# Will this change to a Trainium2 kernel pass its check?

The kernel runs 3 model parts in a row (switch, bloom560, glmedge) on the 8 cores of one Trainium2 chip. It is written with Tile and Bass and kept as a source tree under src/, which a build step joins into one file. The check builds it, runs it in the instruction-level simulator with the race detector on, and compares the outputs with a reference. The source before the change passes.

## The change

~~~diff
--- a/src/bloom560/prepare.py
+++ b/src/bloom560/prepare.py
@@ -2,7 +2,6 @@
 from src.common import columns
 from src.common.arena import BF
 from src.common.kernel import ACTF, ALU
-from src.common.warm import warm
 def zero(k):
     a, g = k.a, k.nc.gpsimd
     for tile in (a.gx2, a.bx2):
@@ -43,11 +42,10 @@
 def biases(k):
     nc, a, v, pe, dve = k.nc, k.a, k.nc.vector, k.pe, k.dve
     pe.wait(v, pe(columns.turn(k, a.bank(7))))
-    warm(k, 3, 4)
     cols = dve(v.tensor_copy(a.cols[:], a.bank(7).bitcast(BF)[:, 0 : columns.NT]))
     dve.wait(nc.tensor, cols)
+    pad(k)
     for m in range(3):
-        warm(k, 3, 2)
         out = a.bank(7)[:, m : m + 1]
         for t in range(KIN):
             nc.tensor.matmul(out, a.wraw2[:, m, t, :], a.ba2[:, t : t + 1], start=t == 0, stop=False)
--- a/src/bloom560/sections.py
+++ b/src/bloom560/sections.py
@@ -13,25 +13,24 @@
         k, "bloom_norm",
         pe="ps comb back_in ident z2 zeros",
         act="ps zeros y0b mv2 z2t",
-        dve="ps y0b st2 mv2 z2 qa2 qb2 v2",
+        dve="ps y0b st2 mv2 z2",
     ):
         touch(k, pe="comb", act="z2t", dve="y0b z2")
         k.act.wait(k.nc.scalar, k.act(k.nc.scalar.activation(k.a.y0b[:, 767:768], k.a.zeros[:, 0:1], ACTF.Copy)))
         front.norm(k, *combine.combine(k))
         finished(k, k.dve, "z2t")
-        prepare.pad(k)
 def attend(k):
     with section(
         k, "bloom_attention",
         pe="ps ident vrows wraw2 ba2 wext2 bx2 wqkv2 zall2_0 zall2_1 vt2 qa2 qb2 k2 p2 pt2 v2 nat2 zeros",
         act="ps zeros bias2 qa2 vt2 v2 s2 negm2 p2 pt2 mix2",
-        dve="ps cols bias2 qb2 k2 alibi2 negm2 s2 pt2 rec2 nat2 mix2",
+        dve="ps cols bias2 qa2 qb2 k2 v2 alibi2 negm2 s2 pt2 rec2 nat2 mix2",
         pool="strip3",
     ):
         glm_front.constants(k)
         touch(k, pe="wqkv2", act="qa2 vt2 v2 p2", dve="k2 qb2 s2 mix2")
         biases = prepare.biases(k)
-        warm(k, 3, 9)
+        warm(k, 3, 10)
         rest(k, "z2t")
         load.load_up(k, (6,))
         k.dve.wait(k.nc.sync, biases)
@@ -52,7 +51,7 @@
         rest(k, "mix2")
         late = load.load_down(k, range(4, 8))
         outproj.begin(k)
-        warm(k, 2, 7)
+        warm(k, 2, 4)
         ticks = outproj.project(k)
         k.pe.wait(nc.sync, ticks[-1])
         loaded = glm_load.load_gate_up(k) | {"g": gain}
--- a/src/common/softmax.py
+++ b/src/common/softmax.py
@@ -1,5 +1,6 @@
 from src.common.arena import BF
 from src.common.kernel import ACTF, ALU
+from src.common.warm import warm
 COLUMNS = (slice(0, 65), slice(65, 130))
 def spread(half, i, n, turned):
     if n == 4:
@@ -128,11 +129,14 @@
         self.mix(n - 3)
         self.turn(n - 1, slice(1, 2))
         self.copy(n - 1)
+        warm(self.k, 1, 1)
         self.send(n - 8, 4)
         self.mix(n - 2)
         self.normalize(n - 4, 3)
         self.mix(n - 1)
+        warm(self.k, 1, 2)
         self.send(n - 4, 3, on_act=True)
         self.normalize(n - 1, 1)
         self.send(n - 1, 1)
+        warm(self.k, 1, 5)
 
--- a/src/glmedge/sections.py
+++ b/src/glmedge/sections.py
@@ -1,5 +1,4 @@
 from src.common.order import finished, section
-from src.common.stream import rest
 from src.common.warm import touch, warm
 from src.glmedge import mlp
 def feed(k):
@@ -12,7 +11,7 @@
         k.nc.scalar.preload_act_table_set("silu_and_others")
         touched = touch(k, pe="w3g own3 y1b", act="x4 gate3 part3_0", spare=4)
         mlp.residual(k)
-        warm(k, 3, 11)
+        warm(k, 3, 5)
         turned = mlp.turn(k)
         k.pe.wait(k.nc.sync, k.pe.n)
         warm(k, 3, 3)
@@ -24,6 +23,5 @@
         mlp.add_up(k, 0)
         finished(k, k.act, "y2_0")
         finished(k, k.dve, "y2_0")
-        mlp.add_up(k, 1)
-        rest(k, "part3_1")
+        k.pe.wait(k.nc.sync, mlp.add_up(k, 1))
 
--- a/src/schedule.py
+++ b/src/schedule.py
@@ -27,9 +27,9 @@
         exchange(k, [(a.x4n[:], a.z4[1:32:2, :])], repeat="R j f -> S (R j) f")
         y1.send()
         glm.feed(k)
-        on_rank0(k, lambda: y0.store(range(4)))
+        on_rank0(k, lambda: (y0.store(range(4)), y1.own(), y1.store(range(2))))
         exchange(k, [(a.parts3_0[:], a.part3_0[:]), (a.parts3_1[:], a.part3_1[:])], rearrange="R (S j) f -> S (R j) f", sizes=dict(j=16))
         glm.finish(k)
-        on_rank0(k, lambda: (y1.own(), y1.store(range(4))))
+        on_rank0(k, lambda: y1.store(range(2, 4)))
         blocks_to_rank0(k, [(a.y2_0, a.y2all_0, slice(0, 1024)), (a.y2_1, a.y2all_1, slice(1024, 2048))], k.outs[2])
 
--- a/src/switch/sections.py
+++ b/src/switch/sections.py
@@ -89,7 +89,6 @@
         k.pool.wait(nc.scalar, zeros)
         k.pool.wait(nc.tensor, late)
         attention.Attention(k, x, ones, {0: [*keys, (k.dve, own)], 1: [(k.act, first_v)]}).run()
-        warm(k, 0, 4)
 def dispatch(k):
     a = k.a
     with section(
~~~

## Review

The diff moves the call of pad from the norm section into biases in src/bloom560/prepare.py and drops two warm calls there. From that hunk: what does pad write, on which engine, and with which waits?

~~~text
$ cat -n src/bloom560/prepare.py | sed -n '1,75p'
1	from src.bloom560.config import BIG, KIN
2	from src.common import columns
3	from src.common.arena import BF
4	from src.common.kernel import ACTF, ALU
5	from src.common.warm import warm
6	def zero(k):
7	    a, g = k.a, k.nc.gpsimd
8	    for tile in (a.gx2, a.bx2):
9	        g.memset(tile[:], 0.0)
10	    return k.pool(g.memset(a.wext2[:, :, 4:6, :], 0.0))
11	def pad(k):
12	    a, v = k.a, k.nc.vector
13	    v.memset(a.qa2[64:128, :], 0.0)
14	    v.memset(a.qb2[0:64, :], 0.0)
15	    k.dve(v.memset(a.v2[:, :, :, 64:65], 1.0))
16	def alongside(k):
17	    a, g, v, s, pool, dve, act = k.a, k.nc.gpsimd, k.nc.vector, k.nc.scalar, k.pool, k.dve, k.act
18	    ints = a.alibi2[:, 1, :].bitcast(a.counti.dtype)
19	    pool.wait(v, pool(g.iota(ints, pattern=[[1, 1024]], base=-896, channel_multiplier=-1)))
20	    dve.wait(v, dve(v.tensor_scalar_mul(a.alibi2[:, 0, :], ints, a.slope2[:, 0:1])))
21	    yield
22	    scaled = dve(v.tensor_scalar_mul(a.alibi2[:, 1, :], ints, a.slope2[:, 1:2]))
23	    yield
24	    dve.wait(g, scaled)
25	    for h in range(2):
26	        out = a.alibi2[:, h, :]
27	        last = g.affine_select(out=out, in_=out, pattern=[[-1, 1024]], compare_op=ALU.is_ge, fill=-BIG, base=896, channel_multiplier=1)
28	    pool(last)
29	    for f, b in ((a.ga2f, a.ga2), (a.gx2f, a.gx2), (a.gm2f, a.gm2)):
30	        v.tensor_copy(f[:], b[:])
31	    cast = dve(v.tensor_copy(a.bm2f[:], a.bm2[:]))
32	    dve.wait(s, cast)
33	    dve.wait(v, cast)
34	    scaled = None
35	    for t in range(KIN + 1):
36	        if scaled is not None:
37	            act.wait(v, scaled)
38	            out = a.wqkv2[0:43, t - 1, :, :]
39	            dve(v.scalar_tensor_tensor(out, a.wext2[0:43, :, t - 1, :], a.gx2f[0:43, t - 1 : t], out, op0=ALU.mult, op1=ALU.add))
40	        if t < KIN:
41	            scaled = act(s.activation(a.wqkv2[:, t, :, :], a.wraw2[:, :, t, :], ACTF.Copy, scale=a.ga2f[:, t : t + 1]))
42	        yield
43	def biases(k):
44	    nc, a, v, pe, dve = k.nc, k.a, k.nc.vector, k.pe, k.dve
45	    pe.wait(v, pe(columns.turn(k, a.bank(7))))
46	    warm(k, 3, 4)
47	    cols = dve(v.tensor_copy(a.cols[:], a.bank(7).bitcast(BF)[:, 0 : columns.NT]))
48	    dve.wait(nc.tensor, cols)
49	    for m in range(3):
50	        warm(k, 3, 2)
51	        out = a.bank(7)[:, m : m + 1]
52	        for t in range(KIN):
53	            nc.tensor.matmul(out, a.wraw2[:, m, t, :], a.ba2[:, t : t + 1], start=t == 0, stop=False)
54	        for t in range(KIN):
55	            last = nc.tensor.matmul(out, a.wext2[0:43, m, t, :], a.bx2[0:43, t : t + 1], start=False, stop=t == KIN - 1)
56	    pe.wait(v, pe(last))
57	    dve.wait(v, cols)
58	    at = columns.AT["bloom560_b_q"]
59	    dve.wait(v, dve(v.tensor_tensor(a.bias2[:, 0:3], a.bank(7)[:, 0:3], a.cols[:, at : at + 3], op=ALU.add)))
60	    return dve(v.tensor_scalar(a.bias2[:, 3:4], a.bias2[:, 0:1], 0.125, None, op0=ALU.mult))
~~~

pad issues three vector memsets on qa2, qb2 and v2 and ticks k.dve only at the last; in biases it would stand after the cols copy. From the diff hunks in src/bloom560/sections.py: what orders those memsets against touch, and which waits surround biases?

~~~text
$ cat -n src/bloom560/sections.py | sed -n '1,75p'
1	from src.bloom560 import attention, front, load, mlp, outproj, prepare
2	from src.common.kernel import ACTF
3	from src.common.norm import LN_EXP
4	from src.common.order import finished, section
5	from src.common.stream import rest
6	from src.common.warm import touch, warm
7	from src.glmedge import front as glm_front
8	from src.glmedge import load as glm_load
9	from src.glmedge import mlp as glm_mlp
10	from src.switch import combine
11	def begin(k):
12	    with section(
13	        k, "bloom_norm",
14	        pe="ps comb back_in ident z2 zeros",
15	        act="ps zeros y0b mv2 z2t",
16	        dve="ps y0b st2 mv2 z2 qa2 qb2 v2",
17	    ):
18	        touch(k, pe="comb", act="z2t", dve="y0b z2")
19	        k.act.wait(k.nc.scalar, k.act(k.nc.scalar.activation(k.a.y0b[:, 767:768], k.a.zeros[:, 0:1], ACTF.Copy)))
20	        front.norm(k, *combine.combine(k))
21	        finished(k, k.dve, "z2t")
22	        prepare.pad(k)
23	def attend(k):
24	    with section(
25	        k, "bloom_attention",
26	        pe="ps ident vrows wraw2 ba2 wext2 bx2 wqkv2 zall2_0 zall2_1 vt2 qa2 qb2 k2 p2 pt2 v2 nat2 zeros",
27	        act="ps zeros bias2 qa2 vt2 v2 s2 negm2 p2 pt2 mix2",
28	        dve="ps cols bias2 qb2 k2 alibi2 negm2 s2 pt2 rec2 nat2 mix2",
29	        pool="strip3",
30	    ):
31	        glm_front.constants(k)
32	        touch(k, pe="wqkv2", act="qa2 vt2 v2 p2", dve="k2 qb2 s2 mix2")
33	        biases = prepare.biases(k)
34	        warm(k, 3, 9)
35	        rest(k, "z2t")
36	        load.load_up(k, (6,))
37	        k.dve.wait(k.nc.sync, biases)
38	        load.load_up(k, (2, 7))
39	        load.load_row_biases(k)
40	        load.load_down(k, range(4))
41	        attention.attention(k, biases)
42	def feed(k):
43	    nc = k.nc
44	    with section(
45	        k, "bloom_mlp",
46	        pe="ps zeros ones brow2 ident y0b got2 wo2 z3 h3t hid2 y1b " + " ".join(f"wd2_{i}" for i in range(8)),
47	        act="ps zeros mv2 shift2 z3 h3t gm2f bm2f hid2 cols r3 gate3",
48	        dve="g3 g3f w3u",
49	    ):
50	        gain = glm_load.load_gain(k)
51	        touch(k, pe="wo2 wu2_0 wu2_3 wu2_6 wu2_2 wu2_7 wd2_0 wd2_1", act="hid2", dve="z3 h3t")
52	        rest(k, "mix2")
53	        late = load.load_down(k, range(4, 8))
54	        outproj.begin(k)
55	        warm(k, 2, 7)
56	        ticks = outproj.project(k)
57	        k.pe.wait(nc.sync, ticks[-1])
58	        loaded = glm_load.load_gate_up(k) | {"g": gain}
59	        ready = outproj.norm(k, ticks)
60	        glm_front.own_rows(k)
61	        finished(k, k.dve, "own3")
62	        gelu = mlp.up(k, ready)
63	        finished(k, k.pe, *(f"wu2_{i}" for i in range(8)))
64	        k.pe.wait(nc.sync, k.pe.n)
65	        glm_load.load_down(k)
66	        nc.scalar.preload_act_table_set(LN_EXP)
67	        glm_mlp.fold(k, loaded, "gate", range(8))
68	        done = mlp.down(k, gelu, late)
69	        warm(k, 3, 10)
70	        glm_front.scale(k, glm_front.round_rows(k, done))
71	        finished(k, k.dve, *"ps st2 mv2 shift2 z3 h3t gm2f bm2f junk3 r3 strip3 w3g z4".split())
72	        glm_mlp.fold(k, loaded, "up", range(8))
~~~

Those lines show no wait added: pad's tick now follows touch in bloom_attention. Hazard one: PE in attention.attention, called at line 41, may read qa2, qb2 or v2 before the memsets. Does src/bloom560/attention.py make PE wait on a later k.dve tick before reading each?

~~~text
$ cat -n src/bloom560/attention.py | sed -n '1,80p'
1	from src.bloom560.qkv import K, Q, TURNED, V, Projection
2	from src.common.softmax import Units, spread
3	class Attention(Units):
4	    order = [(0, range(0, 4)), (1, range(0, 4)), (0, range(4, 8)), (1, range(7, 3, -1))]
5	    units = [(h, i, 128 * i + 128) for h, tiles in order for i in tiles]
6	    on_dve = (1, 3, 5, 7, 9, 11, 13)
7	    def __init__(self, k, projections):
8	        super().__init__(k)
9	        a, self.projections = k.a, projections
10	        self.key, self.v = a.k2, a.v2
11	        self.s, self.p, self.pt, self.nat, self.negm, self.rec, self.back = a.s2, a.p2, a.pt2, a.nat2, a.negm2, a.rec2, a.ident
12	    def wait_for(self, c, *what):
13	        for m in what:
14	            for counter, tick in self.projections[c].ticks[m]:
15	                counter.wait(self.k.nc.tensor, tick)
16	    def score(self, u):
17	        if u % 8 == 0:
18	            self.wait_for(u // 8, Q, K)
19	        if u == 8:
20	            self.wait_for(1, TURNED)
21	        super().score(u)
22	    def turn(self, u, *only):
23	        if u == 1:
24	            self.wait_for(0, V)
25	        super().turn(u, *only)
26	    def mix(self, u):
27	        if u % 8 == 0:
28	            self.wait_for(u // 8, TURNED)
29	        super().mix(u)
30	    def q(self, head, tile):
31	        return (self.k.a.qb2 if head else self.k.a.qa2)[:, 128 * tile : 128 * tile + 128]
32	    def bias(self, head, tile, n):
33	        return self.k.a.alibi2[:, head, 1024 - n : 1024]
34	    def weights(self, p, j):
35	        return p[:, 128 * j : 128 * j + 128]
36	    def sent(self, g, i, n, turned, on_act):
37	        return spread(self.k.a.mix2[64 * (g % 2) : 64 * (g % 2) + 64, :, 64 * (g // 2) : 64 * (g // 2) + 64], i, n, turned)
38	def attention(k, biases):
39	    k.dve.wait(k.nc.scalar, biases)
40	    k.dve.wait(k.nc.vector, biases)
41	    one, two = Projection(k, 0, (1, 0, 5, 7)), Projection(k, 1, (1, 3, 3, 1))
42	    first, second = range(3), range(3, 6)
43	    one.project(K)
44	    one.project(Q)
45	    one.project(V, first)
46	    Attention(k, (one, two)).run({
47	        (1, "score"): lambda: one.project(V, second), (2, "score"): lambda: two.project(K, first),
48	        (2, "turn"): one.turn, (2, "mix"): lambda: two.project(K, second),
49	        (3, "mix"): lambda: two.project(Q, first, one.ticks[Q]), (4, "turn"): lambda: two.project(Q, second),
50	        (5, "turn"): lambda: two.project(V, first, two.ticks[K]), (6, "turn"): lambda: two.project(V, second),
51	        (7, "turn"): two.turn,
52	    })
~~~

attention.py shows ACT and vector waiting on the biases tick at lines 39-40, and PE waiting on projections[c].ticks at lines 12-15, 18 and 24. Following Projection from line 1: which counters do those ticks belong to, and does each follow pad on k.dve or through ACT?

~~~text
$ cat -n src/bloom560/qkv.py | sed -n '1,80p'
1	from src.bloom560.config import KIN
2	from src.common.arena import BF
3	from src.common.kernel import ACTF, ALU
4	Q, K, V, TURNED = range(4)
5	class Projection:
6	    def __init__(self, k, c, banks):
7	        self.k, self.c, self.banks, self.ticks = k, c, banks, {}
8	        self.z = (k.a.zall2_1 if c else k.a.zall2_0)[:]
9	    def project(self, m, steps=range(KIN), free=()):
10	        k, a, c, nc, v, s = self.k, self.k.a, self.c, self.k.nc, self.k.nc.vector, self.k.nc.scalar
11	        for counter, tick in free:
12	            counter.wait(nc.tensor, tick)
13	        cols, bank, head_a, head_b = slice(512 * c, 512 * c + 512), a.bank(self.banks[m]), slice(0, 64), slice(64, 128)
14	        z = self.z.rearrange("p r k (b j) -> p k b r j", b=2)
15	        for t in steps:
16	            last = nc.tensor.matmul(bank.rearrange("p (b r j) -> p b r j", b=2, r=8), a.wqkv2[:, t, m, :], z[:, t, :, :, :], start=t == 0, stop=t == KIN - 1)
17	        if steps[-1] < KIN - 1:
18	            return
19	        tick = k.pe(last)
20	        if m == V:
21	            k.pe.wait(s, tick)
22	            self.ticks[V] = [(k.act, k.act(s.activation(a.vt2[:, cols], bank, ACTF.Identity, bias=a.bias2[:, 2:3])))]
23	            return
24	        k.pe.wait(v, tick)
25	        if m == K:
26	            self.ticks[K] = [(k.dve, k.dve(v.tensor_scalar(a.k2[:, cols], bank, a.bias2[:, 1:2], None, op0=ALU.add)))]
27	            return
28	        k.pe.wait(s, k.pe.n)
29	        one = k.act(s.activation(a.qa2[head_a, cols], bank[head_a, :], ACTF.Identity, bias=a.bias2[head_a, 3:4], scale=0.125))
30	        two = k.dve(v.tensor_scalar(a.qb2[head_b, cols], bank[head_b, :], a.bias2[head_b, 0:1], 0.125, op0=ALU.add, op1=ALU.mult))
31	        self.ticks[Q] = [(k.act, one), (k.dve, two)]
32	    def turn(self):
33	        k, a, c, nc = self.k, self.k.a, self.c, self.k.nc
34	        for counter, tick in self.ticks[V]:
35	            counter.wait(nc.tensor, tick)
36	        vt = a.bank(self.banks[TURNED], dtype=BF)[:, 0:512]
37	        for i in range(4):
38	            last = nc.tensor.transpose(vt[:, 128 * i : 128 * i + 128], a.vt2[:, 512 * c + 128 * i : 512 * c + 128 * i + 128], a.ident[:])
39	        k.pe.wait(nc.scalar, k.pe(last))
40	        out = a.v2[:, 4 * c : 4 * c + 4, :, 0:64]
41	        self.ticks[TURNED] = [(k.act, k.act(nc.scalar.copy(out, vt.rearrange("p (i h e) -> p i h e", i=4, h=2))))]
~~~

qkv.py closes hazard one: Q and K ticks at lines 26 and 30 are k.dve ticks issued after pad, and PE waits on them before score. Hazard two: sections.py line 32 has ACT touch qa2 and v2 while DVE then memsets both. What does touch, and warm, imported from src/common/warm.py, write?

~~~text
$ cat -n src/common/warm.py | sed -n '1,60p'
1	from src.common.kernel import ACTF
2	def warm(k, bank, n):
3	    out = k.a.bank(bank) if isinstance(bank, int) else bank
4	    for _ in range(n):
5	        k.nc.tensor.matmul(out, k.a.zeros[:, 0:128], k.a.zeros[:], start=True, stop=True)
6	def touch(k, pe="", act="", dve="", bank=7, spare=6):
7	    nc, column = k.nc, k.a.first_column
8	    for name in pe.split():
9	        nc.tensor.matmul(k.a.bank(bank)[0:1, 0:1], column(name), k.a.zeros[:, 0:1], start=True, stop=True)
10	    for names, eng, c, row in ((act, nc.scalar, k.act, 0), (dve, nc.vector, k.dve, 32)):
11	        cells = [column(name) for name in names.split()] + [k.a.bank(spare)[row : row + 1, 0:1]]
12	        for cell in cells:
13	            rows = slice(0, 128) if cell.shape[0] == 128 else slice(row, row + 1)
14	            last = eng.activation(cell, k.a.zeros[rows, 0:1], ACTF.Copy) if eng is nc.scalar else eng.memset(cell, 0.0)
15	        c.wait(eng, c(last))
16	    return k.dve.n
~~~

warm.py lines 10-15 answer: ACT touch writes column 0 of qa2 over all 128 rows if its shape has 128 partitions, then makes ACT alone wait on it. pad's qa2[64:128] would overlap it. From prepare.py line 45: does columns.turn make PE, and so DVE, wait on ACT?

~~~text
$ cat -n src/common/columns.py | sed -n '1,60p'
1	from src.common.arena import BF
2	TURNED = (("bloom560_b_up", 32), ("bloom560_b_q", 1), ("bloom560_b_k", 1), ("bloom560_b_v", 1))
3	AT, NT = {}, 0
4	for _name, _n in TURNED:
5	    AT[_name] = NT
6	    NT += _n
7	def direct(k, tile, name, n, first=0, rows=128):
8	    vec = k.ins[name][:]
9	    return k.stream.load(tile, tile[0:rows, 0:n], vec[first : first + rows * n].rearrange("(p c) -> p c", c=n))
10	def load_turned(k):
11	    rows = k.a.vrows
12	    return [k.stream.load(rows, rows[AT[name] : AT[name] + n, :], k.ins[name][:].rearrange("(c p) -> c p", p=128)) for name, n in TURNED]
13	def turn(k, out):
14	    return k.nc.tensor.transpose(out.bitcast(BF)[:, 0:NT], k.a.vrows[0:NT, :], k.a.ident[0:NT, 0:NT])
15	def turned(a, name, i=0):
16	    return a.cols[:, AT[name] + i : AT[name] + i + 1]
~~~

columns.turn is a single transpose of vrows and waits on no ACT tick, so lines 13-14 leave hazard two open. section and finished come from src/common/order.py per sections.py line 4: does section or its tile declarations order instructions of different engines inside one section, or just at its borders?

~~~text
$ cat -n src/common/order.py | sed -n '1,70p'
1	from contextlib import contextmanager
2	class Counter:
3	    def __init__(self, tc, name, engine):
4	        self.sem, self.engine, self.n = tc.alloc_semaphore(name), engine, 0
5	        self.seen = {}
6	    def __call__(self, ins, by=1):
7	        ins.then_inc(self.sem, by)
8	        self.n += by
9	        return self.n
10	    def wait(self, engine, tick):
11	        if tick > self.seen.get(engine, 0):
12	            engine.wait_ge(self.sem, tick)
13	            self.seen[engine] = tick
14	    def reset(self):
15	        self.n, self.seen = 0, {}
16	def finished(k, counter, *names):
17	    k.early.setdefault((counter.sem, counter.n), []).extend(getattr(k.a, x)[:] for x in names)
18	@contextmanager
19	def section(k, name, **uses):
20	    counters = dict(pe=k.pe, act=k.act, dve=k.dve, pool=k.pool)
21	    for c in counters.values():
22	        c.reset()
23	    k.stream.reset()
24	    k.early, done = {}, {}
25	    with k.tc.tile_critical(name=name, done=done):
26	        yield
27	        for which, names in uses.items():
28	            c = counters[which]
29	            assert c.n, (name, which)
30	            done.setdefault((c.sem, c.n), []).extend(getattr(k.a, x)[:] for x in names.split())
31	        for key, tensors in (*k.early.items(), *k.stream.done.items()):
32	            done.setdefault(key, []).extend(tensors)
~~~

order.py shows section passes a done map to tile_critical and adds no wait between engines inside it; the lines do not show what tile_critical itself adds. Hazard two needs the exact cells: where is first_column, what are the shapes of qa2, qb2 and v2, named in the diff, and which sites write or touch them?

~~~text
$ grep -rnE 'first_column|\b(qa2|qb2|v2)\b' src
src/bloom560/sections.py:16:        dve="ps y0b st2 mv2 z2 qa2 qb2 v2",
src/bloom560/sections.py:26:        pe="ps ident vrows wraw2 ba2 wext2 bx2 wqkv2 zall2_0 zall2_1 vt2 qa2 qb2 k2 p2 pt2 v2 nat2 zeros",
src/bloom560/sections.py:27:        act="ps zeros bias2 qa2 vt2 v2 s2 negm2 p2 pt2 mix2",
src/bloom560/sections.py:28:        dve="ps cols bias2 qb2 k2 alibi2 negm2 s2 pt2 rec2 nat2 mix2",
src/bloom560/sections.py:32:        touch(k, pe="wqkv2", act="qa2 vt2 v2 p2", dve="k2 qb2 s2 mix2")
src/bloom560/plan.py:12:        ("y0b", [768], BF), ("z2", [768], BF), ("z2t", [2, 6, 64], BF), ("qa2", [1024], BF), ("qb2", [1024], BF), ("k2", [1024], BF),
src/bloom560/plan.py:13:        ("vt2", [1024], BF), ("v2", [8, 2, 65], BF), ("nat2", [4, 64], BF), end=A0 + 22_016,
src/bloom560/attention.py:10:        self.key, self.v = a.k2, a.v2
src/bloom560/attention.py:31:        return (self.k.a.qb2 if head else self.k.a.qa2)[:, 128 * tile : 128 * tile + 128]
src/bloom560/prepare.py:13:    v.memset(a.qa2[64:128, :], 0.0)
src/bloom560/prepare.py:14:    v.memset(a.qb2[0:64, :], 0.0)
src/bloom560/prepare.py:15:    k.dve(v.memset(a.v2[:, :, :, 64:65], 1.0))
src/bloom560/qkv.py:29:        one = k.act(s.activation(a.qa2[head_a, cols], bank[head_a, :], ACTF.Identity, bias=a.bias2[head_a, 3:4], scale=0.125))
src/bloom560/qkv.py:30:        two = k.dve(v.tensor_scalar(a.qb2[head_b, cols], bank[head_b, :], a.bias2[head_b, 0:1], 0.125, op0=ALU.add, op1=ALU.mult))
src/bloom560/qkv.py:40:        out = a.v2[:, 4 * c : 4 * c + 4, :, 0:64]
src/common/warm.py:7:    nc, column = k.nc, k.a.first_column
src/common/arena.py:26:    def first_column(self, name):
src/common/stream.py:23:    k.stream.load(getattr(k.a, name), k.a.first_column(name)[0:1, :], k.ins["bloom560_b_o"][0:1].unsqueeze(0))
~~~

The grep shows plan.py lines 12-13 placing qa2 as [1024] and v2 as [8, 2, 65], and first_column at src/common/arena.py line 26. Hazard two turns on overlap: does first_column("qa2") cover rows 64 to 127 of column 0, and how are plan tiles made?

~~~text
$ cat -n src/common/arena.py | sed -n '1,60p'
1	from concourse import mybir
2	BF, F32, I32 = mybir.dt.bfloat16, mybir.dt.float32, mybir.dt.int32
3	SIZE = {BF: 2, F32: 4, I32: 4}
4	BYTES = 210_944
5	W0 = 0
6	WD2, WU2, WO2, WQ2 = 0, 65_536, 131_072, 147_456
7	A0 = 158_208
8	C0 = 206_848
9	def nbytes(free, dtype):
10	    n = SIZE[dtype]
11	    for x in free:
12	        n *= x
13	    return n
14	class Arena:
15	    def __init__(self, tc, *plans):
16	        nc = tc.nc
17	        nc.alloc_sbuf_tensor("arena", [128, BYTES], mybir.dt.uint8)
18	        base = nc.sbuf_base - BYTES
19	        self.plan = {}
20	        for plan in plans:
21	            for name, (offset, free, dtype) in plan.items():
22	                assert name not in self.plan and offset % 32 == 0 and offset + nbytes(free, dtype) <= BYTES, name
23	                self.plan[name] = (offset, free, dtype)
24	                setattr(self, name, nc.alloc_sbuf_tensor_at(name, [128, *free], dtype, offset=base + offset))
25	        self.ps = nc.alloc_psum_tensor("ps", [128, 4096], F32)
26	    def first_column(self, name):
27	        column = getattr(self, name)[:]
28	        while len(column.shape) > 2:
29	            column = column[:, 0]
30	        return column[:, 0:1]
31	    def bank(self, b, n=1, dtype=F32):
32	        view = self.ps[:, 512 * b : 512 * (b + n)]
33	        return view if dtype == F32 else view.bitcast(dtype)
34	def stack(base, *items, end=BYTES):
35	    plan, at = {}, base
36	    for name, free, dtype in items:
37	        plan[name] = (at, free, dtype)
38	        at += -(-nbytes(free, dtype) // 32) * 32
39	    assert at <= end, (items[-1][0], at, end)
40	    return plan
~~~

arena.py lines 26-30 with the [128, 1024] tile give qa2[:, 0:1] over 128 rows, so ACT's touch overlaps pad's rows 64 to 127 of that column; lines of the tree read so far order neither. What do the docs say tile_critical orders inside?

~~~text
$ grep -rnE 'tile_critical|race detect|write-write|WAW' docs
(library or docs, not printed)
~~~

docs/trainium-docs/programming-models/02-tile.md line 118 says that Tile puts no waits between the instructions of one critical body, which leaves hazard two open. Hazard three, from the softmax.py hunk: does anything still read bank 1 when the added warm calls write it?

~~~text
$ cat -n src/common/softmax.py | sed -n '66,140p'
66	            self.wait(eng, "turn", u, i)
67	            if u >= 2 and not i:
68	                self.wait(eng, "mix", u - 2)
69	            self.t["copy", u, i] = c, c(copy(self.pt[:, u % 2, 128 * lo : 128 * hi], k.a.bank(bank, dtype=BF)[:, 0 : 128 * (hi - lo)]))
70	    def mix(self, u):
71	        k, nc, (bank, place), taken = self.k, self.k.nc, self.mixed(u), COLUMNS[self.units[u][0]]
72	        if u % 4 == 0 and u >= 8:
73	            self.wait(nc.tensor, "sent", u - 8)
74	        if u == self.last:
75	            self.wait(nc.tensor, "sent", u - 7)
76	        out, v, n = k.a.bank(bank)[:, 128 * place : 128 * place + 65], self.v[:].rearrange("p j h e -> p j (h e)"), self.units[u][2] // 128
77	        for i, lo, hi, _ in self.halves(u):
78	            self.wait(nc.tensor, "copy", u, i)
79	            for j in range(lo, hi):
80	                last = nc.tensor.matmul(out, self.pt[:, u % 2, 128 * j : 128 * j + 128], v[:, j, taken], start=j == 0, stop=j == n - 1)
81	        self.t["mix", u] = k.pe, k.pe(last)
82	    def places(self, first, n):
83	        lo = min(self.mixed(u)[1] for u in range(first, first + n))
84	        return slice(lo, lo + n)
85	    def normalize(self, first, n):
86	        k, v, at = self.k, self.k.nc.vector, self.places(first, n)
87	        out = k.a.bank(self.mixed(first)[0]).rearrange("p (u e) -> p u e", u=4)[:, at, :]
88	        self.wait(v, "mix", first + n - 1)
89	        k.dve.wait(v, k.dve(v.reciprocal(self.rec[:, at], out[:, :, 64])))
90	        self.t["nat", first] = k.dve, k.dve(v.tensor_tensor(self.nat[:, at, :], out[:, :, 0:64], self.rec[:, at].unsqueeze(2).broadcast_to([128, n, 64]), op=ALU.mult))
91	    def send(self, first, n, on_act=False):
92	        k, nc, at, head = self.k, self.k.nc, self.places(first, n), self.units[first][0]
93	        self.wait(nc.tensor, "nat", first)
94	        turned = k.a.bank(self.mixed(first)[0], dtype=BF)[0:64, 0:512]
95	        for u in range(at.start, at.stop):
96	            last = nc.tensor.transpose(turned[:, 128 * u : 128 * u + 128], self.nat[:, u, :], self.back[:])
97	        eng, c = (nc.scalar, k.act) if on_act else (nc.vector, k.dve)
98	        k.pe.wait(eng, k.pe(last))
99	        for out, in_ in self.sent(first // 4, at.start, n, turned[:, 128 * at.start : 128 * at.stop], on_act):
100	            last = self.deliver(eng, head, out, in_, on_act)
101	        self.t["sent", first] = c, c(last)
102	    def deliver(self, eng, head, out, in_, on_act):
103	        return eng.copy(out, in_) if on_act else eng.tensor_copy(out, in_)
104	    def run(self, beside):
105	        n = self.last + 1
106	        for step in range(n):
107	            at = lambda place: beside[step, place]() if (step, place) in beside else None
108	            self.score(step)
109	            self.maximum(step)
110	            if step >= 1:
111	                self.exp(step - 1)
112	            at("score")
113	            if step >= 2:
114	                self.turn(step - 2)
115	                self.copy(step - 2)
116	            at("turn")
117	            if step >= 3:
118	                self.mix(step - 3)
119	            at("mix")
120	            if step % 4 == 3 and step >= 7:
121	                self.normalize(step - 7, 4)
122	            if step % 4 == 0 and step >= 8:
123	                self.send(step - 8, 4)
124	        self.exp(n - 1)
125	        self.turn(n - 2)
126	        self.copy(n - 2)
127	        self.turn(n - 1, slice(0, 1))
128	        self.mix(n - 3)
129	        self.turn(n - 1, slice(1, 2))
130	        self.copy(n - 1)
131	        self.send(n - 8, 4)
132	        self.mix(n - 2)
133	        self.normalize(n - 4, 3)
134	        self.mix(n - 1)
135	        self.send(n - 4, 3, on_act=True)
136	        self.normalize(n - 1, 1)
137	        self.send(n - 1, 1)
~~~

Lines 66-137 do not show which units use bank 1 at the tail, so hazard three stays open. Hazard four, from the schedule.py hunk, could block instead: do y1.own and y1.store, moved before an exchange, depend on that exchange or on y1.send above it?

~~~text
$ grep -rnE 'def (own|store|send|on_rank0|exchange|blocks_to_rank0)\b|\b(y0|y1) = |\by[01]\.|on_rank0\(|self\.(received|arrived|sem|sent|pieces|queue|stage|gathered)\b|sendrecv|all_gather|collective_compute' src
src/switch/qkv.py:31:def own(k, n, ready):
src/schedule.py:9:    y0, y1 = Rows(k, a.y0b, None, k.outs[0]), Rows(k, a.y1b, a.y1all, k.outs[1])
src/schedule.py:23:        y0.own()
src/schedule.py:25:        y0.send()
src/schedule.py:28:        y1.send()
src/schedule.py:30:        on_rank0(k, lambda: y0.store(range(4)))
src/schedule.py:33:        on_rank0(k, lambda: (y1.own(), y1.store(range(4))))
src/common/stream.py:4:        self.queue = tc.nc.sync
src/common/stream.py:14:            self.queue.wait_ge(sem, self.counts[i])
src/common/stream.py:15:        self.queue.dma_start(out=out, in_=in_).then_inc(sem, 16)
src/common/order.py:4:        self.sem, self.engine, self.n = tc.alloc_semaphore(name), engine, 0
src/common/order.py:7:        ins.then_inc(self.sem, by)
src/common/order.py:12:            engine.wait_ge(self.sem, tick)
src/common/exchange.py:5:def exchange(k, parts, **pattern):
src/common/exchange.py:12:def on_rank0(k, work):
src/common/exchange.py:36:    def own(self):
src/common/exchange.py:38:    def send(self):
src/common/exchange.py:41:    def store(self, blocks):
src/common/exchange.py:46:def blocks_to_rank0(k, tiles, out):
src/common/exchange.py:52:    on_rank0(k, lambda: [sync.dma_start(out=out[16:, cols], in_=every[16:, :]) for _, every, cols in tiles])
src/common/softmax.py:91:    def send(self, first, n, on_act=False):
src/common/softmax.py:99:        for out, in_ in self.sent(first // 4, at.start, n, turned[:, 128 * at.start : 128 * at.stop], on_act):
~~~

The grep placed y1.send at schedule.py line 28 and Rows.own and store in src/common/exchange.py, but not their bodies, so hazard four stays open like hazard three. The remaining question for the check: does it report the unordered ACT and DVE writes to qa2?

## Verdict

1. The change moves pad's memsets of qa2, qb2 and v2 from bloom_norm into biases, inside bloom_attention, and moves warm matmuls and y1 stores.
2. Before, pad ended in its own section, whose done map (order.py lines 25-30) listed qa2 under dve; the ACT touch came in the next section.
3. Now touch (sections.py line 32) runs first: on ACT it writes qa2[:, 0:1] over 128 rows (warm.py lines 10-14, arena.py lines 26-30). Then pad on DVE writes qa2[64:128, :]. Column 0 of rows 64 to 127 is shared.
4. touch makes ACT alone wait on the k.act tick (warm.py line 15). Before pad, biases makes DVE wait for PE's transpose alone (prepare.py line 45), and columns.turn waits on no ACT tick. Tile puts no waits between the instructions of one critical body (02-tile.md line 118). The writes are unordered.
5. PE reads are covered: the K and Q ticks (qkv.py lines 26 and 30) follow pad on k.dve, and PE waits on them (attention.py lines 12-18). ACT's later writes follow biases (attention.py line 39). ACT's touch of v2 is element 0, not pad's column 64.
6. Open: bank 1 at the tail of softmax.py, the y1 stores moved before the exchange, the glmedge edits. The bodies deciding them were not read.
7. The heaviest risk is step 4. Both writers store zero, but the detector likely reports the pair as a race.

Forecast: data race.

## The check

~~~text
tile_stack_switch_bloom560_glmedge.py: 40 modules, 1707 lines
E   concourse.bass_interp.WorkerRaceCondition: Worker process crashed during simulation: 1 (exit code 1), 2 (exit code 1), 4 (exit code 1), 5 (exit code 1), 6 (exit code 1), 7 (exit code 1), 8 (exit code 1)
E   Worker 1 raised bass_rust.RaceCondition: Single-core race (core 0)
E   WRITE(timed_kernel/qa2_203) without proper synchronization with prior op WRITE(timed_kernel/qa2_203) which is Activation instruction #89, but this WRITE is only synchronized with Activation instructions through #88.
E   Prior Instruction I-1999 : ACT Activation out=[dt.bfloat16@timed_kernel/qa2_203_set:[[1024, 128], [1, 1]]] in=[dt.bfloat16@timed_kernel/zeros_105_set:[[512, 128], [1, 1]], 0, 1, 0] func=ActivationFunctionType.Copy  layer=timed_kernel
E   Current Instruction I-2015 : DVE Memset out=[dt.uint32@timed_kernel/qa2_203_set+32768:[[512, 64], [1, 512]]] mode=Const constant=0  layer=timed_kernel
E   Prior WRITE AP: PhysicalAccessPattern(ap=[[1024, 128], [1, 1]], offset=0, dtype=dt.bfloat16, dynamic_ap_info=None, memref='timed_kernel/qa2_203', memsetref='timed_kernel/qa2_203_set', shape_register=None, bass_ap=None)
E   Current WRITE AP: PhysicalAccessPattern(ap=[[512, 64], [1, 512]], offset=32768, dtype=dt.uint32, dynamic_ap_info=None, memref='timed_kernel/qa2_203', memsetref='timed_kernel/qa2_203_set', shape_register=None, bass_ap=None)
E   Shadow view of prior WRITE:542
E   Shadow view of current WRITE:1010
E   Prior Instruction Traceback:
E     File "test_sim_stack_switch_bloom560_glmedge.py", line 1161, in test_tile_stack_switch_bloom560_glmedge
E       _rtest()
E     File "test_sim_stack_switch_bloom560_glmedge.py", line 867, in test_tile_stack_switch_bloom560_glmedge
E       _ret = tile_stack_switch_bloom560_glmedge_kernel(tc, ins, outs)
E     File "src/main.py:29, in tile_stack_switch_bloom560_glmedge_kernel
E       schedule__run(k)
E     File "src/schedule.py:22, in schedule__run
E       bloom560_sections__attend(k)
E     File "src/bloom560/sections.py:31, in bloom560_sections__attend
E       common_warm__touch(k, pe="wqkv2", act="qa2 vt2 v2 p2", dve="k2 qb2 s2 mix2")
E     File "src/common/warm.py:14, in common_warm__touch
E       last = eng.activation(cell, k.a.zeros[rows, 0:1], common_kernel__ACTF.Copy) if eng is nc.scalar else eng.memset(cell, 0.0)
E   Current Instruction Traceback:
E     File "test_sim_stack_switch_bloom560_glmedge.py", line 1161, in test_tile_stack_switch_bloom560_glmedge
E       _rtest()
E     File "test_sim_stack_switch_bloom560_glmedge.py", line 867, in test_tile_stack_switch_bloom560_glmedge
E       _ret = tile_stack_switch_bloom560_glmedge_kernel(tc, ins, outs)
E     File "src/main.py:29, in tile_stack_switch_bloom560_glmedge_kernel
E       schedule__run(k)
E     File "src/schedule.py:22, in schedule__run
E       bloom560_sections__attend(k)
E     File "src/bloom560/sections.py:32, in bloom560_sections__attend
E       biases = bloom560_prepare__biases(k)
E     File "src/bloom560/prepare.py:47, in bloom560_prepare__biases
E       bloom560_prepare__pad(k)
E     File "src/bloom560/prepare.py:12, in bloom560_prepare__pad
E       v.memset(a.qa2[64:128, :], 0.0)
E   caused by RuntimeError: in instruction I-2015: OpDebugInfo(OpDebugInfoData { op_name: None, tensorizer_id: None, filename: Some("tile_stack_switch_bloom560_glmedge.py"), lineno: Some(740), bass_funcname: Some("bloom560_prepare__pad"), kernel_name: Some("test_tile_stack_switch_bloom560_glmedge:timed_kernel"), 
E   (The other workers' errors are in this exception's `raised`, and on stderr.)
1 failed
~~~

## Finding the cause

The output confirms hazard two: DVE's memset I-2015 at prepare.py line 12 is ordered with ACT only through #88, while touch's qa2 write is ACT #89. Hazard three is still open: do lines 1-65 of softmax.py, from the hunk, show who uses bank 1 at the tail?

~~~text
$ cat -n src/common/softmax.py | sed -n '1,70p'
1	from src.common.arena import BF
2	from src.common.kernel import ACTF, ALU
3	from src.common.warm import warm
4	COLUMNS = (slice(0, 65), slice(65, 130))
5	def spread(half, i, n, turned):
6	    if n == 4:
7	        return [(half.rearrange("p s (b j) -> p b s j", b=2), turned.rearrange("p (b s j) -> p b s j", b=2, s=8))]
8	    pairs, at = [], 0
9	    while n:
10	        m, b, s = 2 - i % 2 if n > 1 else 1, i // 2, 4 * (i % 2)
11	        pairs.append((half[:, s : s + 4 * m, 32 * b : 32 * b + 32], turned[:, at : at + 128 * m].rearrange("p (s j) -> p s j", j=32)))
12	        i, n, at = i + m, n - m, at + 128 * m
13	    return pairs
14	class Units:
15	    key = v = s = p = pt = nat = negm = rec = back = None
16	    units = on_dve = ()
17	    def __init__(self, k):
18	        self.k, self.t, self.last = k, {}, len(self.units) - 1
19	    def wait(self, engine, *key):
20	        counter, tick = self.t[key]
21	        counter.wait(engine, tick)
22	    def mixed(self, u):
23	        return (6 + u // 4 % 2 if u < self.last else 7 - u // 4 % 2), self.units[u][1] % 4
24	    def halves(self, u):
25	        n = self.units[u][2] // 128
26	        mid = (n + 1) // 2 if u == self.last else n
27	        return [(i, lo, hi, bank) for i, lo, hi, bank in ((0, 0, mid, 4 + u % 2), (1, mid, n, 0)) if lo < hi]
28	    def score(self, u):
29	        k, nc, (head, tile, n) = self.k, self.k.nc, self.units[u]
30	        if u >= 2:
31	            self.wait(nc.tensor, "max", u - 2)
32	        out = k.a.bank(2 * (u % 2), 2)
33	        for x in range(0, n, 512):
34	            last = nc.tensor.matmul(out[:, x : min(n, x + 512)], self.q(head, tile), self.key[:, x : min(n, x + 512)], start=True, stop=True)
35	        self.t["score", u] = k.pe, k.pe(last)
36	    def maximum(self, u):
37	        k, v, (head, tile, n) = self.k, self.k.nc.vector, self.units[u]
38	        self.wait(v, "score", u)
39	        if u >= 2:
40	            self.wait(v, "exp", u - 2, 0)
41	        self.t["max", u] = k.dve, k.dve(v.tensor_tensor_reduce(
42	            out=self.s[:, u % 2, 0:n], in0=k.a.bank(2 * (u % 2), 2)[:, 0:n], in1=self.bias(head, tile, n), scale=-1.0, scalar=3.0e38,
43	            op0=ALU.add, op1=ALU.min, accum_out=self.negm[:, u : u + 1],
44	        ))
45	    def exp(self, u):
46	        k, s = self.k, self.k.nc.scalar
47	        self.wait(s, "max", u)
48	        if u >= 2:
49	            self.wait(s, "turn", u - 2, 0)
50	        for i, lo, hi, _ in self.halves(u):
51	            x = slice(128 * lo, 128 * hi)
52	            self.t["exp", u, i] = k.act, k.act(s.activation(self.p[:, u % 2, x], self.s[:, u % 2, x], ACTF.Exp, bias=self.negm[:, u : u + 1], scale=-1.0))
53	    def turn(self, u, only=slice(None)):
54	        k, nc = self.k, self.k.nc
55	        for i, lo, hi, bank in self.halves(u)[only]:
56	            self.wait(nc.tensor, "exp", u, i)
57	            if u >= 2:
58	                self.wait(nc.tensor, *(("max", u - 1) if i else ("copy", u - 2, 0)))
59	            for j in range(lo, hi):
60	                last = nc.tensor.transpose(k.a.bank(bank, dtype=BF)[:, 128 * (j - lo) : 128 * (j - lo) + 128], self.weights(self.p[:, u % 2, :], j), k.a.ident[:])
61	            self.t["turn", u, i] = k.pe, k.pe(last)
62	    def copy(self, u):
63	        k, nc = self.k, self.k.nc
64	        on_dve = u in self.on_dve or u == self.last
65	        eng, c, copy = (nc.vector, k.dve, nc.vector.tensor_copy) if on_dve else (nc.scalar, k.act, nc.scalar.copy)
66	        for i, lo, hi, bank in self.halves(u):
67	            self.wait(eng, "turn", u, i)
68	            if u >= 2 and not i:
69	                self.wait(eng, "mix", u - 2)
70	            self.t["copy", u, i] = c, c(copy(self.pt[:, u % 2, 128 * lo : 128 * hi], k.a.bank(bank, dtype=BF)[:, 0 : 128 * (hi - lo)]))
~~~

The grep before the run listed the definitions of own, send and store in src/common/exchange.py but no bodies, so hazard four is open. From the schedule.py hunk: on which engine do y1.own and y1.store run when placed before the exchange?

~~~text
$ cat -n src/common/exchange.py | sed -n '1,56p'
1	from concourse import mybir
2	from concourse.replica_groups import get_cc_xor_peer_info
3	from src.common.arena import BF
4	from src.common.kernel import CORES
5	def exchange(k, parts, **pattern):
6	    sent = k.nc.gpsimd.remote_dma_broadcast_local_sem_inc * len(parts)
7	    with k.tc.collective(replica_groups=CORES, shared_outs=[out for out, _ in parts], sems=len(parts) + 1) as cc:
8	        for (out, in_), sem in zip(parts, cc.sems):
9	            inc = cc.remote_dma_broadcast_einops(out, in_, remote_sem=sem, local_sem=cc.sems[-1], **pattern)
10	            cc.wait_inc(sem, inc, acquire=[out])
11	        cc.wait_inc(cc.sems[-1], sent, acquire_for_writing=[in_ for _, in_ in parts], block_collective=True)
12	def on_rank0(k, work):
13	    for arm in k.tc.SwitchCoreId([mybir.EngineType.SP], n=128):
14	        if arm.logical % 8 == 0:
15	            work()
16	def to_rank0(k, moves):
17	    tc = k.tc
18	    with tc.collective(replica_groups=CORES, shared_outs=[every for _, every, _ in moves], sems=len(moves), stream=moves[0][0].tensor.name) as cc:
19	        for arm in tc.SwitchCoreId([mybir.EngineType.Pool], n=128):
20	            rank = arm.logical % 8
21	            if rank:
22	                peer = get_cc_xor_peer_info(arm.logical, rank, node_id_4=arm.node_id_4)
23	                route = dict(pid=peer.peer_pid, routing_id=peer.peer_routing_id, dma_engine_mask=peer.peer_dma_mask)
24	                for (part, _, place), sem in zip(moves, cc.sems):
25	                    cc.remote_dma(place(rank), part, remote_sem=sem, **route)
26	                continue
27	            cc.wait_entry_barrier(synchronizes=[])
28	            masks = [get_cc_xor_peer_info(arm.logical ^ r, r, node_id_4=arm.node_id_4).peer_dma_mask for r in range(1, 8)]
29	            for (_, every, _), sem in zip(moves, cc.sems):
30	                cc.wait_inc(sem, sum(mask.bit_count() for mask in masks), acquire=[every])
31	class Rows:
32	    def __init__(self, k, tile, every, out):
33	        self.k, self.tile, self.through_hbm = k, tile, every is None
34	        self.every = k.nc.dram_tensor(f"{tile.name}_all", [8, 128, tile.shape[1]], BF) if self.through_hbm else every
35	        self.rows = out[:, :].rearrange("(b r j) f -> b j r f", b=4, r=8)
36	    def own(self):
37	        self.k.nc.sync.dma_start(out=self.rows[:, :, 0, :], in_=self.tile[:])
38	    def send(self):
39	        every, hbm = self.every, self.through_hbm
40	        to_rank0(self.k, [(self.tile[:], every[:, :, :], (lambda rank: every[rank, :, :]) if hbm else (lambda rank: every[:, rank, :]))])
41	    def store(self, blocks):
42	        for b in blocks:
43	            rows = slice(32 * b, 32 * b + 32)
44	            part = self.every[1:, rows, :].rearrange("r j f -> j r f") if self.through_hbm else self.every[rows, 1:, :]
45	            self.k.nc.sync.dma_start(out=self.rows[b, :, 1:, :], in_=part)
46	def blocks_to_rank0(k, tiles, out):
47	    sync = k.nc.sync
48	    place = lambda every: lambda rank: every[16 * rank : 16 * rank + 16, :]
49	    for tile, _, cols in tiles:
50	        k.nc.scalar.dma_start(out=out[0:16, cols], in_=tile[0:16, :])
51	    to_rank0(k, [(tile[0:16, :], every[:, :], place(every)) for tile, every, _ in tiles])
52	    on_rank0(k, lambda: [sync.dma_start(out=out[16:, cols], in_=every[16:, :]) for _, every, cols in tiles])
~~~

softmax.py line 58 makes PE wait on the max of unit last-1 before the last turn if a second half exists, and exchange.py lines 36-45 show own and store as plain sync DMAs; the schedule.py hunk issues those of y1 after y1.send. Where are mlp.add_up and rest, and which classes use Units?

~~~text
$ grep -rnE 'def add_up|def rest|rest\(k|part3_1|\(Units\)|units = |order = |warm\(k, 1|add_up\(' src
src/bloom560/sections.py:34:        rest(k, "z2t")
src/bloom560/sections.py:51:        rest(k, "mix2")
src/bloom560/attention.py:3:class Attention(Units):
src/bloom560/attention.py:4:    order = [(0, range(0, 4)), (1, range(0, 4)), (0, range(4, 8)), (1, range(7, 3, -1))]
src/bloom560/attention.py:5:    units = [(h, i, 128 * i + 128) for h, tiles in order for i in tiles]
src/switch/sections.py:106:        rest(k, "mix1")
src/switch/sections.py:126:        rest(k, "sent")
src/switch/attention.py:4:class Attention(Units):
src/switch/attention.py:5:    units = [(0, i, 1024) for i in range(8)] + [(1, i, 1024) for i in range(4)]
src/switch/load.py:19:    order = "e (k p) f -> p (e k) f" if name == "down" else "e (p k) f -> p (e k) f"
src/schedule.py:31:        exchange(k, [(a.parts3_0[:], a.part3_0[:]), (a.parts3_1[:], a.part3_1[:])], rearrange="R (S j) f -> S (R j) f", sizes=dict(j=16))
src/common/stream.py:22:def rest(k, name):
src/common/softmax.py:16:    units = on_dve = ()
src/glmedge/sections.py:8:        act="ps zeros gate3 part3_1 x4",
src/glmedge/sections.py:9:        dve="ps gate3 hid3 part3_1",
src/glmedge/sections.py:23:        mlp.add_up(k, 0)
src/glmedge/sections.py:26:        k.pe.wait(k.nc.sync, mlp.add_up(k, 1))
src/glmedge/mlp.py:65:        c(copy((a.part3_1 if n // 2 else a.part3_0)[:, 512 * (n % 2) : 512 * (n % 2) + 512], a.bank(BANKS[n])))
src/glmedge/mlp.py:69:def add_up(k, half):
src/glmedge/plan.py:5:    **stack(A0 + 22_016, ("part3_0", [1024], BF), ("part3_1", [1024], BF), ("parts3_0", [1024], BF), ("parts3_1", [1024], BF)),
~~~

Both Units lists end in an odd last unit with a second half, so PE has waited on the max of the even unit before it, the last to score into banks 0 and 1. The grep did not show what rest does or add_up returns. From mlp.py line 69: is add_up's result a k.pe tick?

~~~text
$ cat -n src/glmedge/mlp.py | sed -n '10,85p'
10	            v.wait_ge(*ticket)
11	        dve.wait(v, dve(v.tensor_copy(a.g3f[:], a.g3[:])))
12	    for ticket in loaded.pop(name, ()):
13	        v.wait_ge(*ticket)
14	    w = a.w3g if name == "gate" else a.w3u
15	    for t in tiles:
16	        last = v.tensor_scalar_mul(w[:, 0, t, :], w[:, 0, t, :], a.g3f[:, 0, t : t + 1])
17	    dve.wait(v, dve(last))
18	    for t in tiles:
19	        last = v.scalar_tensor_tensor(w[:, 0, t, :], w[:, 1, t, :], a.g3f[:, 1, t : t + 1], w[:, 0, t, :], op0=ALU.mult, op1=ALU.add)
20	    dve(last)
21	def turn(k):
22	    nc, a, act = k.nc, k.a, k.act
23	    ticks = []
24	    for half, bank in enumerate((5, 6)):
25	        out = a.bank(bank, dtype=BF)[:, 0:512]
26	        for t in range(4):
27	            last = nc.tensor.transpose(out[:, 128 * t : 128 * t + 128], a.x4n[:, 4 * half + t :: KT], a.ident[:])
28	        k.pe.wait(nc.scalar, k.pe(last))
29	        ticks.append(act(nc.scalar.copy(a.x4[:, 4 * half : 4 * half + 4, :], out.rearrange("p (k r) -> p k r", k=4))))
30	    return ticks
31	def gate_up(k, turned, touched):
32	    nc, a, pe, v, s, dve, act = k.nc, k.a, k.pe, k.nc.vector, k.nc.scalar, k.dve, k.act
33	    hid = a.hid3[:].rearrange("p m t -> p (m t)")
34	    ticks = []
35	    for i, w in enumerate((a.w3g, a.w3u)):
36	        for first, n in ((0, 4), (4, 2)):
37	            if first:
38	                k.dve.wait(nc.tensor, touched)
39	            for m in range(first, first + n):
40	                out = a.bank(3 + 2 * i + first // 4)[:, 128 * (m % 4) : 128 * (m % 4) + 128]
41	                for t in range(KT):
42	                    act.wait(nc.tensor, turned[i or t // 4])
43	                    last = nc.tensor.matmul(out, w[:, 0, t, 128 * m : 128 * m + 128], a.x4[:, t, :], start=t == 0, stop=t == KT - 1)
44	            tick = pe(last)
45	            pe.wait(v if i else s, tick)
46	            lo, hi = 128 * first, 128 * (first + n)
47	            if i == 0:
48	                gate = act(s.activation(a.gate3[:, lo:hi], a.bank(3 + first // 4)[:, 0 : hi - lo], ACTF.Silu))
49	            else:
50	                act.wait(v, gate)
51	                ticks.append(dve(v.tensor_tensor(hid[:, lo:hi], a.gate3[:, lo:hi], a.bank(5 + first // 4)[:, 0 : hi - lo], op=ALU.mult)))
52	    return ticks
53	def residual(k):
54	    a = k.a
55	    for n in range(4):
56	        k.nc.tensor.matmul(a.bank(BANKS[n]), a.own3[0:32, :], a.y1b[0:32, 512 * (n % 2) : 512 * (n % 2) + 512], start=True, stop=False)
57	def down(k, hid):
58	    nc, a, pe = k.nc, k.a, k.pe
59	    for n in range(4):
60	        for m in range(FT):
61	            k.dve.wait(nc.tensor, hid[m // 4])
62	            last = nc.tensor.matmul(a.bank(BANKS[n]), a.hid3[:, m, :], a.wd3[:, m, 512 * n : 512 * n + 512], start=False, stop=m == FT - 1)
63	        eng, c, copy = (nc.vector, k.dve, nc.vector.tensor_copy) if n % 2 else (nc.scalar, k.act, nc.scalar.copy)
64	        pe.wait(eng, pe(last))
65	        c(copy((a.part3_1 if n // 2 else a.part3_0)[:, 512 * (n % 2) : 512 * (n % 2) + 512], a.bank(BANKS[n])))
66	        if n == 1:
67	            finished(k, k.act, "part3_0")
68	            finished(k, k.dve, "part3_0")
69	def add_up(k, half):
70	    nc, a, pe = k.nc, k.a, k.pe
71	    parts, y2 = ((a.parts3_0, a.y2_0), (a.parts3_1, a.y2_1))[half]
72	    for n in range(2):
73	        cols, out = slice(512 * n, 512 * n + 512), a.bank(BANKS[2 * half + n])[0:16, :]
74	        tick = pe(nc.tensor.matmul(out, a.same16[:], parts[:, cols], start=True, stop=True))
75	        eng, c, copy = (nc.vector, k.dve, nc.vector.tensor_copy) if n % 2 else (nc.scalar, k.act, nc.scalar.copy)
76	        pe.wait(eng, tick)
77	        c(copy(y2[0:16, cols], out))
78	    return tick
~~~

mlp.py lines 74-78 answer the question: add_up returns a k.pe tick, so the glmedge wait is sound. The remaining fault is the pair on qa2. Would one DVE wait on the ACT tick of touch, placed before pad, let the kernel pass?

RaceCondition names two writes of qa2: ACT's activation on column 0 of all 128 rows, issued by touch (warm.py line 14, called from sections.py line 31), and DVE's memset of rows 64 to 127 in pad (prepare.py line 12). touch ticks k.act after its last activation and makes ACT alone wait on it (warm.py line 15). Before pad, biases makes DVE wait on PE's transpose alone, which waits on no ACT tick, and Tile puts no waits between the instructions of one critical body. DVE is thus ordered with ACT through #88, not #89. The added pad(k) line in biases set it off; in bloom_norm, the section before, the memset preceded this touch. A wait of DVE on k.act.n before pad orders the pair.

~~~diff
--- a/src/bloom560/prepare.py
+++ b/src/bloom560/prepare.py
@@ -44,6 +44,7 @@
     pe.wait(v, pe(columns.turn(k, a.bank(7))))
     cols = dve(v.tensor_copy(a.cols[:], a.bank(7).bitcast(BF)[:, 0 : columns.NT]))
     dve.wait(nc.tensor, cols)
+    k.act.wait(v, k.act.n)
     pad(k)
     for m in range(3):
         out = a.bank(7)[:, m : m + 1]
~~~

The kernel likely passes: DVE waits for touch's ACT tick before the three memsets, ACT's later writes to qa2 still follow the biases tick, and PE still waits on k.dve ticks issued after pad. The remaining risk is the moved y1 stores, whose ordering Tile likely handles.

~~~text
tile_stack_switch_bloom560_glmedge.py: 40 modules, 1708 lines
Relative error of output 0 in the simulator: 4.140e-03
Relative error of output 1 in the simulator: 6.874e-03
Relative error of output 2 in the simulator: 7.981e-03
1 passed
~~~

## Why

In src/bloom560/sections.py, `attend` calls `touch`, whose ACT activation writes column 0 of `qa2` on all 128 rows, and then `biases`. The change calls `pad` inside `biases`, where a DVE memset writes `qa2[64:128, :]`, which shares part of that column. `touch` makes ACT alone wait on its ACT tick, and before `pad`, `biases` makes DVE wait only for PE's transpose. The first run raised RaceCondition on this pair: DVE was synchronized with ACT through #88, and touch's write of `qa2` was #89. Adding only `k.act.wait(v, k.act.n)` before `pad(k)`, with the other edits kept, made the kernel pass.

Here the overlapping ACT and DVE writes of `qa2` passed with `pad` in the section before `touch`, or after it behind a DVE wait on the ACT tick, and raced after it without that wait.

Read before the verdict: src/bloom560/prepare.py:1-75, src/bloom560/sections.py:1-75, src/bloom560/attention.py:1-80, src/bloom560/qkv.py:1-80, src/common/warm.py:1-60, src/common/columns.py:1-60, src/common/order.py:1-70, src/common/arena.py:1-60, src/common/softmax.py:66-140.
